# Will this change to a Trainium2 kernel pass its check?

The kernel runs 3 model parts in a row (fnetb, mingru, cerebras) on the 8 cores of one Trainium2 chip. It is written with Tile and Bass and kept as a source tree under src/, which a build step joins into one file. The check builds it, runs it in the instruction-level simulator with the race detector on, and compares the outputs with a reference. The source before the change passes.

## The change

~~~diff
--- a/src/cerebras/heads.py
+++ b/src/cerebras/heads.py
@@ -1,14 +1,13 @@
 from concourse import mybir
 from src.common import ring
 from src.common.ready import nudge
-from src.common.tick import wait, waits
+from src.common.tick import wait
 from src.cerebras.config import Q_BIAS
 IDENTITY = mybir.ActivationFunctionType.Identity
 def of_head(ap, i):
     return ap.rearrange("p (b h) -> p h b", h=3)[:, i]
 def query(core, ready):
     c, mem, order = core, core.mem, list(ready)
-    waits(c.PE, c.second_read)
     w = c.stream.use(*(f"cq{k}" for k in range(3)))
     for i in range(3):
         for k in order:
--- a/src/cerebras/mix.py
+++ b/src/cerebras/mix.py
@@ -1,23 +1,25 @@
 from src.common.tick import wait, waits
-def new(core, spread, valued):
+def new(core, spread):
     c, mem = core, core.mem
     wait(c.PE, c.dve, spread)
-    wait(c.PE, c.act, valued)
+    wait(c.PE, c.act, c.valued)
     for i in range(3):
         to = c.bank[1][:, 0:192].rearrange("p (b h) -> p h b", h=3)[:, i]
         ins = c.PE.matmul(to, lhsT=mem["new_v"][:, 128 * i : 128 * i + 128], rhs=mem["spread"][:, i, :], start=False, stop=i == 2, skip_group_check=True)
     return ins
-def cached(core, ready, add_new):
+def whole(core, ready, spread, receive):
     c, mem, out = core, core.mem, core.bank[1]
     order = [(i, half) for half in (0, 1) for i in (0, 1, 2)] + [(i, half) for i in range(3, 16) for half in (0, 1)]
     for i, half in order:
+        if (i, half) == (10, 0):
+            receive()
         wait(c.PE, c.dve, ready[half])
         waits(c.PE, c.stream.placed[f"value{i}"])
         for q in range(3 * i, 3 * i + 3):
             for s in (2 * half, 2 * half + 1):
                 lhsT, rhs = mem["values"][:, q, 128 * s : 128 * s + 128], mem["weights_t"][:, s, 4 * q : 4 * q + 4]
                 c.PE.matmul(out[:, 4 * q : 4 * q + 4], lhsT=lhsT, rhs=rhs, start=q == s == 0, stop=False, skip_group_check=True)
-    ins = add_new()
+    ins = new(c, spread)
     c.marks["mixed"] = c.pe, c.pe.by(ins)
     wait(c.DVE, *c.pe.now)
     v = c.dve.by(c.DVE.tensor_copy(mem["mix_t"][:], out[:, 0:192]))
--- a/src/cerebras/out.py
+++ b/src/cerebras/out.py
@@ -7,7 +7,7 @@
     wait(c.PE, c.pool, c.sliced)
     c.PE.matmul(out, lhsT=mem["ident"][:], rhs=mem["x_slice"][:], start=True, stop=False)
     c.PE.matmul(out, lhsT=mem["ones"][:], rhs=mem["o_bias"][:], start=False, stop=False)
-    warm(c, 40)
+    warm(c, 12)
     wait(c.PE, *c.links.mix.now)
     for head in range(12):
         g, i = divmod(head, 3)
--- a/src/cerebras/pair.py
+++ b/src/cerebras/pair.py
@@ -11,7 +11,6 @@
     wait(c.DVE, c.pe, k)
     piece = c.bank[3][:, 0:384].rearrange("p (i t) -> p i t", i=3)[:, :, 64:128]
     v = c.dve.by(c.DVE.tensor_copy(mem["k_out"][:].rearrange("p (i t) -> p i t", i=3), piece))
-    wait(c.POOL, *c.links.pair[4].now)
     wait(c.POOL, c.dve, v)
     c.links.to_pair(c.links.keys, c.links.sent, mem["k_in"][:], mem["k_out"][:])
     c.holds(c.dve, mem["k_out"], c.bank[3])
@@ -46,5 +45,5 @@
     ring.done(c, 4, c.act)
     c.holds(c.pe, *c.names("ident", "v_in"), c.bank[4])
     c.holds(c.act, mem["new_v"])
-    return c.act.n
+    c.valued = c.act.n
 
--- a/src/cerebras/plan.py
+++ b/src/cerebras/plan.py
@@ -4,8 +4,8 @@
     "quarter": ("const", 6624, (128, 192), BF),
     "flipped_keys": ("keys", 0, (128, 192, 128), BF), "values": ("values", 0, (128, 48, 512), BF),
     "row_in": ("act", 16896, (128, 768), BF), "rows_in": ("act", 23040, (128, 768), BF), "stat_in": ("act", 39584, (128, 8), F32),
-    "h_half": ("act", 6144, (128, 6, 128), BF), "gained": ("act", 7680, (128, 384), F32), "k_out": ("act", 9216, (128, 192), BF),
-    "k_in": ("act", 9600, (128, 192), BF), "v_out": ("act", 9984, (128, 384), BF), "v_in": ("act", 10752, (64, 384), BF),
+    "h_half": ("act", 10240, (128, 6, 128), BF), "gained": ("act", 1536, (128, 384), F32), "k_out": ("act", 11776, (128, 192), BF),
+    "k_in": ("act", 18432, (128, 192), BF), "v_out": ("act", 23040, (128, 384), BF), "v_in": ("act", 21696, (64, 384), BF),
     "all_mix": ("act", 26112, (128, 8, 192), BF),
     "all_x": ("act", 18432, (128, 8, 102), F32), "x_sent": ("act", 29600, (128, 102), F32), "h_t": ("act", 3072, (128, 12, 64), BF), "q_t": ("act", 4608, (128, 192), BF),
     "k_t": ("act", 4992, (128, 192), BF), "qk": ("act", 5376, (128, 192), F32), "new_v": ("act", 36608, (64, 384), BF),
--- a/src/common/shared.py
+++ b/src/common/shared.py
@@ -4,7 +4,7 @@
     "send": ("act", 12288, (128, 768), BF), "rows": ("act", 13824, (128, 768), BF), "keep": ("act", 15360, (128, 768), BF),
     **{f"recv{e}": ("act", 16896 + 1536 * e, (128, 768), BF) for e in range(4)},
     "stat": ("act", 39424, (128, 8), F32), "raw": ("act", 39456, (128, 12), F32), "spare": ("act", 39520, (128, 8), F32),
-    "recv4": ("act", 19968, (128, 768), BF), "own": ("act", 38528, (128, 2, 128), BF),
+    "recv4": ("act", 31584, (128, 768), BF), "own": ("act", 38528, (128, 2, 128), BF),
     "square_sums": ("act", 39552, (128, 2), F32), "diag": ("act", 13824, (128, 128), BF),
 }
 
--- a/src/plan.py
+++ b/src/plan.py
@@ -28,8 +28,8 @@
     rows.insert(rows.index(down[3]), lambda: core.stream.keep(DEEP))
     deep, shallow = (lambda: core.stream.keep(DEEP)), (lambda: core.stream.keep(DEPTH))
     rows += [*gates[1:3], shallow, *gates[3:], *keys(2, 4), *y, *o, *keys(4, 7), deep, *gated[:2], *early(0, 2), *keys(7, 10), *gated[2:], shallow]
-    rows += [*gated_down, *early(2, 4), deep, *early(4, 8), *keys(10, 14), shallow, *keys(14, 16), *later(8, 12), ("block sent",), *heads[:2], ("rows sent",)]
-    rows += [*heads[2:], *later(12, 16), *dense[:4]]
-    rows += [("mixed",), lambda: core.stream.cut_at(SHORT), *dense[4:7], ("summed",), *dense[7:9], lambda: core.stream.cut_at(RUN), *dense[9:]]
+    rows += [*keys(10, 14), *gated_down, deep, *early(2, 8), shallow, *keys(14, 16), *later(8, 12), ("block sent",), *heads[:2], ("rows sent",)]
+    rows += [*heads[2:], *later(12, 16), *dense[:7]]
+    rows += [("mixed",), lambda: core.stream.cut_at(SHORT), *dense[7:9], ("summed",), lambda: core.stream.cut_at(RUN), *dense[9:]]
     core.stream.list(rows)
 
--- a/src/schedule.py
+++ b/src/schedule.py
@@ -137,19 +137,20 @@
     summed = sums.receive(c, 3)
     rows = c.mem["rows"]
     a, d = sums.copy(c, 0, rows, [n for _, n in summed])
-    c.second = blocks.product(c, 1, counts)
+    c.gated = counts
     wait(c.POOL, *c.links.cast.now)
     wait(c.POOL, c.act, a)
     wait(c.POOL, c.dve, d)
     row_in, stat_in = c.mem["row_in"], c.mem["stat_in"][:, 0:4]
     own, other = (lambda t: lambda r: t[64 * (r % 2) : 64 * (r % 2) + 64]), (lambda t: lambda r: t[64 - 64 * (r % 2) : 128 - 64 * (r % 2)])
-    c.marks["rows sent"] = c.pool, c.links.fan_out(c.links.rows, (row_in[0:64], own(rows[:])))
+    c.links.fan_out(c.links.rows, (row_in[0:64], own(rows[:])))
+    c.marks["rows sent"] = c.pool, c.links.fan_out(c.links.others, (row_in[64:128], other(rows[:])))
     c.stream.pump()
     counted = norm.stats(c, [rows[:, 0:384], rows[:, 384:768]], cerebras.EPS, True, [(c.act, a), (c.dve, d)], quick=True)
     wait(c.POOL, *counted[1])
     stat = c.mem["stat"][:, 0:4]
-    v = c.links.fan_out(c.links.stats, (stat_in[0:64], own(stat)), await_=(c.links.rows, c.links.stats))
-    c.links.fan_out(c.links.others, (row_in[64:128], other(rows[:])), (stat_in[64:128], other(stat)))
+    c.links.fan_out(c.links.stats, (stat_in[0:64], own(stat)))
+    v = c.links.fan_out(c.links.others, (stat_in[64:128], other(stat)), await_=(c.links.rows, c.links.stats))
     c.holds(c.pool, *c.names("rows", "row_in", "stat", "stat_in"))
     c.holds(c.dve, rows)
     return v
@@ -166,8 +167,6 @@
     assert c.keys.n == BANKS
     c.stream.pump()
     normalized = intake.normalize(c, [(c.pool, arrived)], slice(0, 64))
-    a, d = sums.send(c, 4, c.second)
-    c.second_read = [(c.act, a), (c.dve, d)]
     warm(c, 24)
     ready = intake.flip(c, normalized)
     normalized = intake.normalize(c, [c.links.others.now], slice(64, 128))
@@ -177,9 +176,8 @@
     preload(c, F.Exp)
     scores.cached(c, c.keys, q, 0, 48)
     k = heads.key(c, half)
+    pair.send_key(c, k)
     residual(c)
-    pair.send_key(c, k)
-    blocks.second(c)
     scores.cached(c, c.keys, q, 48, 160)
     multiplied = scores.multiply(c, q, pair.receive_key(c))
     scored = scores.cached(c, c.keys, q, 160, 192)
@@ -189,12 +187,15 @@
     shared = lambda: pair.send_value(c, heads.value(c))
     d, a, spread = weights.rows(c, scored, new, shared)
     ready = weights.columns(c, d, a)
-    mixed = mix.cached(c, ready, lambda: mix.new(c, spread, pair.receive_value(c)))
+    mixed = mix.whole(c, ready, spread, lambda: pair.receive_value(c))
     preload(c, F.Sqrt)
     mix.exchange(c, mixed)
     c.stream.pump()
+    a, d = sums.send(c, 4, blocks.product(c, 1, c.gated))
+    c.second_read = [(c.act, a), (c.dve, d)]
 def dense_part(c):
     output.exchange(c, output.project(c))
+    blocks.second(c)
     c.stream.pump()
     c.holds(c.pool, *c.parts[0])
     wait(c.POOL, *c.dve.now)
~~~

## Review

The diff moves the second half of the gated product, sums.send 4 and blocks.second to later places in src/schedule.py, and moves several tiles of src/cerebras/plan.py. Which statements stand in src/schedule.py from the first changed hunk to the end of dense_part, and in which order did the old code run these sends and waits?

~~~text
$ cat -n src/schedule.py | sed -n '128,207p'
128	    counts = gated.up(c, mem["xt0"], ready)
129	    preload(c, F.Sqrt)
130	    c.stream.pump()
131	    sums.send(c, 3, blocks.product(c, 0, counts), s=0)
132	    c.marks["block sent"] = c.sum_sent
133	    c.stream.pump()
134	    c.keys.flip("adadadada")
135	    return counts
136	def hand_over(c, counts):
137	    summed = sums.receive(c, 3)
138	    rows = c.mem["rows"]
139	    a, d = sums.copy(c, 0, rows, [n for _, n in summed])
140	    c.second = blocks.product(c, 1, counts)
141	    wait(c.POOL, *c.links.cast.now)
142	    wait(c.POOL, c.act, a)
143	    wait(c.POOL, c.dve, d)
144	    row_in, stat_in = c.mem["row_in"], c.mem["stat_in"][:, 0:4]
145	    own, other = (lambda t: lambda r: t[64 * (r % 2) : 64 * (r % 2) + 64]), (lambda t: lambda r: t[64 - 64 * (r % 2) : 128 - 64 * (r % 2)])
146	    c.marks["rows sent"] = c.pool, c.links.fan_out(c.links.rows, (row_in[0:64], own(rows[:])))
147	    c.stream.pump()
148	    counted = norm.stats(c, [rows[:, 0:384], rows[:, 384:768]], cerebras.EPS, True, [(c.act, a), (c.dve, d)], quick=True)
149	    wait(c.POOL, *counted[1])
150	    stat = c.mem["stat"][:, 0:4]
151	    v = c.links.fan_out(c.links.stats, (stat_in[0:64], own(stat)), await_=(c.links.rows, c.links.stats))
152	    c.links.fan_out(c.links.others, (row_in[64:128], other(rows[:])), (stat_in[64:128], other(stat)))
153	    c.holds(c.pool, *c.names("rows", "row_in", "stat", "stat_in"))
154	    c.holds(c.dve, rows)
155	    return v
156	def residual(c):
157	    x_slice, row_in = c.mem["x_slice"], c.mem["row_in"]
158	    wait(c.POOL, *c.links.others.now)
159	    columns = lambda r, i: row_in[64 * i : 64 * i + 64, 192 * (r % 4) : 192 * (r % 4) + 192]
160	    c.sliced = c.links.put_in_order(c.links.slices, lambda h: x_slice[64 * h : 64 * h + 64, :], columns)
161	    c.holds(c.pool, row_in, x_slice)
162	def attention(c, arrived):
163	    mem = c.mem
164	    c.stream.pump()
165	    c.keys.flip("adadadada")
166	    assert c.keys.n == BANKS
167	    c.stream.pump()
168	    normalized = intake.normalize(c, [(c.pool, arrived)], slice(0, 64))
169	    a, d = sums.send(c, 4, c.second)
170	    c.second_read = [(c.act, a), (c.dve, d)]
171	    warm(c, 24)
172	    ready = intake.flip(c, normalized)
173	    normalized = intake.normalize(c, [c.links.others.now], slice(64, 128))
174	    warm(c, 6)
175	    q = heads.query(c, ready)
176	    half = intake.flip_others(c, normalized)
177	    preload(c, F.Exp)
178	    scores.cached(c, c.keys, q, 0, 48)
179	    k = heads.key(c, half)
180	    residual(c)
181	    pair.send_key(c, k)
182	    blocks.second(c)
183	    scores.cached(c, c.keys, q, 48, 160)
184	    multiplied = scores.multiply(c, q, pair.receive_key(c))
185	    scored = scores.cached(c, c.keys, q, 160, 192)
186	    new = scores.new(c, multiplied)
187	    c.stream.pump()
188	    scored = scores.copy(c, scored)
189	    shared = lambda: pair.send_value(c, heads.value(c))
190	    d, a, spread = weights.rows(c, scored, new, shared)
191	    ready = weights.columns(c, d, a)
192	    mixed = mix.cached(c, ready, lambda: mix.new(c, spread, pair.receive_value(c)))
193	    preload(c, F.Sqrt)
194	    mix.exchange(c, mixed)
195	    c.stream.pump()
196	def dense_part(c):
197	    output.exchange(c, output.project(c))
198	    c.stream.pump()
199	    c.holds(c.pool, *c.parts[0])
200	    wait(c.POOL, *c.dve.now)
201	    send_rows(c, 1, lambda r: c.mem["keep" if r % 2 else "rows"][:])
202	    warm(c, 90)
203	    ready = widen.flip(c, widen.normalize(c))
204	    preload(c, F.Gelu_apprx_tanh)
205	    warm(c, 12)
206	    dense.exchange(c, dense.shares(c, ready))
207	    c.holds(c.pool, *c.parts[1])
~~~

The lines show one fan_out on c.links.others with two pieces after the statistics, and the change makes it two fan_outs, the first before the statistics. Where in src/ are fan_out, put_in_order, to_pair, the links others, pair, mix and blocks.product, blocks.second and c.second_read defined or used?

~~~text
$ grep -rnE 'fan_out|put_in_order|to_pair|links\.(others|pair|mix|keys|slices)|second_read|blocks\.|c\.second|self\.(others|pair|rows|stats|mix)\b|c\.sent|def (product|second|send|receive|copy)\b' src
src/schedule.py:47:    blocks.mark_own(c)
src/schedule.py:131:    sums.send(c, 3, blocks.product(c, 0, counts), s=0)
src/schedule.py:140:    c.second = blocks.product(c, 1, counts)
src/schedule.py:146:    c.marks["rows sent"] = c.pool, c.links.fan_out(c.links.rows, (row_in[0:64], own(rows[:])))
src/schedule.py:151:    v = c.links.fan_out(c.links.stats, (stat_in[0:64], own(stat)), await_=(c.links.rows, c.links.stats))
src/schedule.py:152:    c.links.fan_out(c.links.others, (row_in[64:128], other(rows[:])), (stat_in[64:128], other(stat)))
src/schedule.py:158:    wait(c.POOL, *c.links.others.now)
src/schedule.py:160:    c.sliced = c.links.put_in_order(c.links.slices, lambda h: x_slice[64 * h : 64 * h + 64, :], columns)
src/schedule.py:169:    a, d = sums.send(c, 4, c.second)
src/schedule.py:170:    c.second_read = [(c.act, a), (c.dve, d)]
src/schedule.py:173:    normalized = intake.normalize(c, [c.links.others.now], slice(64, 128))
src/schedule.py:182:    blocks.second(c)
src/common/sums.py:2:def product(core, s, terms):
src/common/sums.py:12:def copy(core, s, out, counts):
src/common/sums.py:21:def send(core, e, counts, s=1):
src/common/sums.py:28:    c.sum_sent = c.pool, c.links.to_pair(c.links.pair[e], c.links.sent, into[:], out[:])
src/common/sums.py:31:def receive(core, e):
src/common/sums.py:33:    wait(c.PE, *c.links.pair[e].now)
src/common/sums.py:43:    c.links.to_pair(c.links.shared[e], c.links.lent, xt[:, 1], xt[:, 0])
src/common/stream.py:24:        self.rows, self.loads, self.by_name, self.next, self.head, self.issued = [], [], {}, 0, 0, 0
src/common/stream.py:30:                self.rows.append(row)
src/common/stream.py:37:            self.rows.append(load)
src/common/stream.py:45:        while self.next < len(self.rows) and self.write(self.rows[self.next]):
src/common/exchange.py:21:        self.pair, self.shared = ([tick(f"{n}{e}") for e in range(k)] for n, k in (("pair", 5), ("shared", 3)))
src/common/exchange.py:22:        self.ends, self.mix, self.x = (tick(n) for n in ("ends_in", "mix_in", "x_in"))
src/common/exchange.py:24:        self.rows, self.stats, self.slices = (tick(n) for n in ("rows_in", "stats_in", "slices_in"))
src/common/exchange.py:25:        self.others, self.keys, self.news = (tick(n) for n in ("others_in", "keys_in", "news_in"))
src/common/exchange.py:30:    def to_pair(self, arrived, read, theirs, mine):
src/common/exchange.py:69:    def fan_out(self, arrived, *pieces, await_=()):
src/common/exchange.py:71:        def send(arm, rank):
src/common/exchange.py:79:    def put_in_order(self, arrived, theirs, mine):
src/fnetb/down.py:2:def product(core, s, xt, ready):
src/fnetb/columns.py:2:def product(core, s, ready):
src/mingru/blocks.py:11:def product(core, b, counts):
src/mingru/blocks.py:23:def second(core):
src/mingru/blocks.py:25:    wait(c.DVE, *c.links.pair[4].now)
src/mingru/blocks.py:26:    waits(c.DVE, c.second_read)
src/mingru/out.py:2:def product(core, s, name, chunks, ready, bias=None):
src/mingru/carry.py:30:def receive(core):
src/cerebras/mix.py:32:    c.links.gather(c.links.mix, mem["all_mix"][:], mem["mix_t"][:], settle=False)
(47 lines in all)
~~~

The grep points to src/common/exchange.py lines 21 to 79 for the links, to src/common/sums.py lines 2 to 43 and to src/mingru/blocks.py lines 11 to 26. How do to_pair, fan_out and put_in_order count and wait on each arrival semaphore, so that two fan_outs on others still give the total the readers wait for?

~~~text
$ cat -n src/common/exchange.py | sed -n '14,93p'
14	    assert engines(to) == 8, to
15	    return to
16	class Links:
17	    def __init__(self, core):
18	        tick = lambda name: Tick(core.tc, name, fresh=True)
19	        self.core = core
20	        self.sent, self.lent, self.cast, self.read = (tick(n) for n in ("sent", "lent", "cast", "read"))
21	        self.pair, self.shared = ([tick(f"{n}{e}") for e in range(k)] for n, k in (("pair", 5), ("shared", 3)))
22	        self.ends, self.mix, self.x = (tick(n) for n in ("ends_in", "mix_in", "x_in"))
23	        self.shares = tick("shares_in")
24	        self.rows, self.stats, self.slices = (tick(n) for n in ("rows_in", "stats_in", "slices_in"))
25	        self.others, self.keys, self.news = (tick(n) for n in ("others_in", "keys_in", "news_in"))
26	        self.hello = tick("hello")
27	        self.root = [tick(f"root{i}") for i in range(3)]
28	        self.reads = dict.fromkeys(range(8), 0)
29	        self.waited = dict.fromkeys(range(8), 0)
30	    def to_pair(self, arrived, read, theirs, mine):
31	        c = self.core
32	        for arm in c.POOL.switch_core_id(n=ARMS):
33	            c.POOL.remote_dma(theirs, mine, arrived.sem, read.sem, **route(arm, arm.logical % 8 ^ 1))
34	        arrived.arrives(16)
35	        read.arrives(16)
36	        return c.pool.by(c.POOL.nop())
37	    def gather(self, arrived, theirs, mine, settle=True, pattern="R p f -> S p R f"):
38	        c, G = self.core, self.core.POOL
39	        G.remote_dma_broadcast_einops(theirs, mine, arrived.sem, self.cast.sem, repeat=pattern)
40	        self.cast.arrives(G.remote_dma_broadcast_local_sem_inc)
41	        arrived.arrives(16)
42	        if settle:
43	            wait(G, *self.cast.now)
44	        c.pool.by(G.nop())
45	    def deal(self, arrived, theirs, mine):
46	        c, G = self.core, self.core.POOL
47	        G.remote_dma_broadcast_einops(theirs, mine, arrived.sem, self.cast.sem, rearrange="R p (S f) -> S p R f")
48	        self.cast.arrives(G.remote_dma_broadcast_local_sem_inc)
49	        arrived.arrives(16)
50	        wait(G, *self.cast.now)
51	        c.pool.by(G.nop())
52	    def arms(self, send, landed=None, settle=True):
53	        c, after = self.core, dict(self.reads)
54	        for arm in c.POOL.switch_core_id(n=ARMS):
55	            rank = arm.logical % 8
56	            after[rank] = self.reads[rank] + send(arm, rank)
57	            if landed:
58	                if settle and after[rank] > self.waited[rank]:
59	                    c.POOL.wait_ge(self.read.sem, after[rank])
60	                landed(rank)
61	        self.reads = after
62	        if landed and settle:
63	            self.waited = dict(after)
64	        return c.pool.by(c.POOL.nop())
65	    def transfer(self, arm, rank, arrived, theirs, mine, by=route):
66	        to = by(arm, rank)
67	        self.core.POOL.remote_dma(theirs, mine, arrived.sem, self.read.sem, **to)
68	        return engines(to)
69	    def fan_out(self, arrived, *pieces, await_=()):
70	        G, transfer = self.core.POOL, self.transfer
71	        def send(arm, rank):
72	            to = range(rank, 8, 2) if rank < 2 else ()
73	            return sum(transfer(arm, r, arrived, theirs, mine(r), share_out) for theirs, mine in pieces for r in to)
74	        def landed(rank):
75	            for tick in await_:
76	                G.wait_ge(tick.sem, 8)
77	        arrived.arrives(8 * len(pieces))
78	        return self.arms(send, landed if await_ else None, settle=False)
79	    def put_in_order(self, arrived, theirs, mine):
80	        send = lambda arm, rank: sum(self.transfer(arm, rank, arrived, theirs(rank % 2 ^ i), mine(rank, i)) for i in (0, 1))
81	        return self.arms(send, lambda rank: self.core.POOL.wait_ge(arrived.sem, 32))
82	    def to_root(self, i, theirs, mine):
83	        G, arrived = self.core.POOL, self.root[i]
84	        send = lambda arm, rank: self.transfer(arm, 0, arrived, theirs(rank), mine(rank))
85	        return self.arms(send, lambda rank: G.wait_ge(arrived.sem, 96) if rank == 0 else None)
86	    def greet(self, after):
87	        c, t = self.core, self.core.mem["hello"]
88	        v = c.dve.by(c.DVE.memset(t[:, 0:8], 0.0))
89	        wait(c.POOL, c.dve, v)
90	        wait(c.POOL, *after)
91	        send = lambda arm, rank: self.transfer(arm, rank ^ 1, self.hello, t[:, 8:16], t[:, 0:8])
92	        self.arms(send, lambda rank: c.POOL.wait_ge(self.hello.sem, 16))
93	        c.holds(c.dve, t)
~~~

The earlier grep points to src/mingru/blocks.py lines 11 to 26, where second waits on the pair link 4 and on c.second_read. Which tiles and PSUM banks do product and second read and write, and which waits order them on each engine?

~~~text
$ cat -n src/mingru/blocks.py | sed -n '1,60p'
1	from concourse import bass, mybir
2	from src.common import sums
3	from src.common.tick import wait, waits
4	ADD = mybir.AluOpType.add
5	def mark_own(core):
6	    c, own, ident = core, core.mem["own"], core.mem["ident"]
7	    v = c.dve.by(c.DVE.memset(own[:], 0.0))
8	    wait(c.DVE, c.dve, v)
9	    c.dve.by(c.DVE.tensor_copy(own[:].rearrange("p b t -> p (b t)")[:, bass.ds(c.slots[0][0], 128)], ident[:]))
10	    c.holds(c.dve, own, ident)
11	def product(core, b, counts):
12	    c, mem = core, core.mem
13	    w, terms = c.stream.use(*(f"md{k}" for k in range(4))), []
14	    for f in range(8):
15	        rhs = lambda h, f=f: w[f // 2][:, f % 2, 384 * h : 384 * h + 384]
16	        terms.append((mem["hidden"][:, f, 128 * b : 128 * b + 128], rhs, (c.dve, counts[f // 2, 1])))
17	    terms.append((mem["own"][:, b, :], lambda h: mem["keep"][:, 384 * h : 384 * h + 384], c.owned))
18	    done = sums.product(c, b, terms)
19	    c.holds(c.pe, *c.names("hidden", "own", "keep"))
20	    if b:
21	        c.stream.free(*(f"md{k}" for k in range(4)))
22	    return done
23	def second(core):
24	    c, mem = core, core.mem
25	    wait(c.DVE, *c.links.pair[4].now)
26	    waits(c.DVE, c.second_read)
27	    c.dve.by(c.DVE.tensor_tensor(mem["keep"][:], mem["send"][:], mem["recv4"][:], op=ADD))
28	    c.holds(c.dve, *c.names("keep", "send", "recv4"))
~~~

The exchange lines show that each fan_out piece adds 8 engine arrivals, so two fan_outs on others total 16 and .now stands at 16 for both readers; blocks.py shows product reading hidden, own and keep and freeing md0 to md3. The tile moves now matter: which tiles lie in the act region of src/cerebras/plan.py?

~~~text
$ cat -n src/cerebras/plan.py | sed -n '1,40p'
1	from src.common.arena import BF, F32
2	TENSORS = {
3	    "v_bias": ("const", 5440, (1, 384), BF), "o_bias": ("const", 6208, (1, 192), BF), "ones32": ("const", 6592, (128, 1), F32),
4	    "quarter": ("const", 6624, (128, 192), BF),
5	    "flipped_keys": ("keys", 0, (128, 192, 128), BF), "values": ("values", 0, (128, 48, 512), BF),
6	    "row_in": ("act", 16896, (128, 768), BF), "rows_in": ("act", 23040, (128, 768), BF), "stat_in": ("act", 39584, (128, 8), F32),
7	    "h_half": ("act", 6144, (128, 6, 128), BF), "gained": ("act", 7680, (128, 384), F32), "k_out": ("act", 9216, (128, 192), BF),
8	    "k_in": ("act", 9600, (128, 192), BF), "v_out": ("act", 9984, (128, 384), BF), "v_in": ("act", 10752, (64, 384), BF),
9	    "all_mix": ("act", 26112, (128, 8, 192), BF),
10	    "all_x": ("act", 18432, (128, 8, 102), F32), "x_sent": ("act", 29600, (128, 102), F32), "h_t": ("act", 3072, (128, 12, 64), BF), "q_t": ("act", 4608, (128, 192), BF),
11	    "k_t": ("act", 4992, (128, 192), BF), "qk": ("act", 5376, (128, 192), F32), "new_v": ("act", 36608, (64, 384), BF),
12	    "spread": ("act", 37376, (64, 3, 64), BF), "scores": ("act", 0, (128, 192), F32), "weights": ("act", 768, (64, 384), BF),
13	    "fourfold": ("act", 23040, (64, 3, 4, 128), BF), "weights_t": ("act", 34656, (128, 4, 192), BF), "mix_t": ("act", 36192, (128, 192), BF),
14	    "x_own": ("act", 37760, (128, 192), F32), "end_bias": ("act", 30368, (1, 192), BF),
15	    "x_slice": ("act", 30752, (128, 192), BF), "peak": ("act", 31136, (64, 16), F32), "y_own": ("act", 31200, (128, 192), BF),
16	    "wide_rows": ("act", 31584, (128, 1536), BF), "h2_t": ("act", 0, (128, 12, 128), BF), "hidden3": ("act", 3072, (128, 6, 128), BF),
17	    "shares": ("act", 6144, (128, 1536), BF), "came": ("act", 9216, (128, 8, 192), BF),
18	}
19	def by_fours(source):
20	    return source.rearrange("b h s e -> (b h s e)").rearrange("(q p x) -> p q x", p=128, x=512)
21	def keys(ins, first, last):
22	    source = by_fours(ins["cerebras_k_past"])
23	    return [(f"key{i}", source[:, 3 * i : 3 * i + 3, :], (128, 3, 512), 2) for i in range(first, last)]
24	def values(ins, tensor, first, last, key):
25	    source = by_fours(ins["cerebras_v_past"])
26	    return [(f"value{i}", source[:, 3 * i : 3 * i + 3, :], tensor, tensor[:, 3 * i : 3 * i + 3, :], key) for i in range(first, last)]
27	def heads(ins):
28	    chunks = lambda name, c: ins[f"cerebras_w_{name}"].rearrange("(k c p) d -> k p c d", p=128, c=c)
29	    return [(f"c{n}{k}", chunks(n, 2 * u)[k], (128, 2 * u, 384), u) for n, u in (("q", 2), ("k", 1), ("v", 1)) for k in range(3)]
30	def dense(ins):
31	    up = ins["cerebras_w_up"].rearrange("(k c p) d -> k p c d", p=128, c=2)
32	    down = ins["cerebras_w_down"]
33	    rows = [("co", ins["cerebras_w_o"].rearrange("(c p) d -> p c d", p=128), (128, 12, 192), 3)]
34	    return rows + [(f"cu{k}", up[k], (128, 2, 768), 2) for k in range(6)] + [(f"cd{k}", down[128 * k : 128 * k + 128, :], (128, 1536), 2) for k in range(6)]
~~~

The diff places tiles at act offsets 1536, 10240, 11776, 18432, 21696, 23040 and 31584 and product(c, 1) now reads hidden late. Which other tiles of src/ are placed in act, and at what offsets and sizes?

~~~text
$ grep -rnE '"act", ?[0-9(]' src
src/common/shared.py:3:    "xt0": ("act", 0, (128, 2, 6, 128), BF), "xt1": ("act", 3072, (128, 2, 6, 128), BF), "hidden": ("act", 6144, (128, 12, 256), BF),
src/common/shared.py:4:    "send": ("act", 12288, (128, 768), BF), "rows": ("act", 13824, (128, 768), BF), "keep": ("act", 15360, (128, 768), BF),
src/common/shared.py:5:    **{f"recv{e}": ("act", 16896 + 1536 * e, (128, 768), BF) for e in range(4)},
src/common/shared.py:6:    "stat": ("act", 39424, (128, 8), F32), "raw": ("act", 39456, (128, 12), F32), "spare": ("act", 39520, (128, 8), F32),
src/common/shared.py:7:    "recv4": ("act", 19968, (128, 768), BF), "own": ("act", 38528, (128, 2, 128), BF),
src/common/shared.py:8:    "square_sums": ("act", 39552, (128, 2), F32), "diag": ("act", 13824, (128, 128), BF),
src/fnetb/plan.py:7:    "wide": ("values", LATER + 9216, (128, 768), F32), "gain_row": ("act", 23040, (1, 768), BF), "bias_row": ("act", 24576, (1, 768), BF),
src/mingru/plan.py:10:    "step_t": ("act", 35680, (12, 128), F32), "steps_t": ("act", 31584, (96, 2, 128), F32), "picked": ("act", 32608, (96, 128), F32), "opened": ("act", 3072, (128, 2, 256), BF),
src/cerebras/plan.py:6:    "row_in": ("act", 16896, (128, 768), BF), "rows_in": ("act", 23040, (128, 768), BF), "stat_in": ("act", 39584, (128, 8), F32),
src/cerebras/plan.py:7:    "h_half": ("act", 6144, (128, 6, 128), BF), "gained": ("act", 7680, (128, 384), F32), "k_out": ("act", 9216, (128, 192), BF),
src/cerebras/plan.py:8:    "k_in": ("act", 9600, (128, 192), BF), "v_out": ("act", 9984, (128, 384), BF), "v_in": ("act", 10752, (64, 384), BF),
src/cerebras/plan.py:9:    "all_mix": ("act", 26112, (128, 8, 192), BF),
src/cerebras/plan.py:10:    "all_x": ("act", 18432, (128, 8, 102), F32), "x_sent": ("act", 29600, (128, 102), F32), "h_t": ("act", 3072, (128, 12, 64), BF), "q_t": ("act", 4608, (128, 192), BF),
src/cerebras/plan.py:11:    "k_t": ("act", 4992, (128, 192), BF), "qk": ("act", 5376, (128, 192), F32), "new_v": ("act", 36608, (64, 384), BF),
src/cerebras/plan.py:12:    "spread": ("act", 37376, (64, 3, 64), BF), "scores": ("act", 0, (128, 192), F32), "weights": ("act", 768, (64, 384), BF),
src/cerebras/plan.py:13:    "fourfold": ("act", 23040, (64, 3, 4, 128), BF), "weights_t": ("act", 34656, (128, 4, 192), BF), "mix_t": ("act", 36192, (128, 192), BF),
src/cerebras/plan.py:14:    "x_own": ("act", 37760, (128, 192), F32), "end_bias": ("act", 30368, (1, 192), BF),
src/cerebras/plan.py:15:    "x_slice": ("act", 30752, (128, 192), BF), "peak": ("act", 31136, (64, 16), F32), "y_own": ("act", 31200, (128, 192), BF),
src/cerebras/plan.py:16:    "wide_rows": ("act", 31584, (128, 1536), BF), "h2_t": ("act", 0, (128, 12, 128), BF), "hidden3": ("act", 3072, (128, 6, 128), BF),
src/cerebras/plan.py:17:    "shares": ("act", 6144, (128, 1536), BF), "came": ("act", 9216, (128, 8, 192), BF),
~~~

The first grep points to src/common/sums.py lines 2 to 43 for product, copy, send and receive. Which banks does product write, what does send wait on before it overwrites the send tile, and does it guard the partner's recv4?

~~~text
$ cat -n src/common/sums.py | sed -n '1,60p'
1	from src.common.tick import wait
2	def product(core, s, terms):
3	    c, counts = core, []
4	    for h in (0, 1):
5	        for i, (lhsT, rhs, ready) in enumerate(terms):
6	            if ready:
7	                wait(c.PE, *ready)
8	            ins = c.PE.matmul(c.bank[2 * s + h][:, 0:384], lhsT=lhsT, rhs=rhs(h), start=i == 0, stop=i == len(terms) - 1)
9	        counts.append(c.pe.by(ins))
10	    c.holds(c.pe, c.bank[2 * s], c.bank[2 * s + 1])
11	    return counts
12	def copy(core, s, out, counts):
13	    c = core
14	    wait(c.ACT, c.pe, counts[0])
15	    a = c.act.by(c.ACT.copy(out[:, 0:384], c.bank[2 * s][:, 0:384]))
16	    wait(c.DVE, c.pe, counts[1])
17	    d = c.dve.by(c.DVE.tensor_copy(out[:, 384:768], c.bank[2 * s + 1][:, 0:384]))
18	    c.holds(c.act, out, c.bank[2 * s])
19	    c.holds(c.dve, out, c.bank[2 * s + 1])
20	    return a, d
21	def send(core, e, counts, s=1):
22	    c, out, into = core, core.mem["send"], core.mem[f"recv{e}"]
23	    for eng in (c.ACT, c.DVE):
24	        wait(eng, *c.links.sent.now)
25	    a, d = copy(c, s, out, counts)
26	    wait(c.POOL, c.act, a)
27	    wait(c.POOL, c.dve, d)
28	    c.sum_sent = c.pool, c.links.to_pair(c.links.pair[e], c.links.sent, into[:], out[:])
29	    c.holds(c.pool, into, out)
30	    return a, d
31	def receive(core, e):
32	    c, counts, came = core, [], core.mem[f"recv{e}"]
33	    wait(c.PE, *c.links.pair[e].now)
34	    for h in (0, 1):
35	        ins = c.PE.matmul(c.bank[h][:, 0:384], lhsT=c.mem["ident"][:], rhs=came[:, 384 * h : 384 * h + 384], start=False, stop=True, skip_group_check=True)
36	        counts.append((c.pe, c.pe.by(ins)))
37	    c.holds(c.pe, came, c.mem["ident"], c.bank[0], c.bank[1])
38	    return counts
39	def share(core, e, xt, ready):
40	    c = core
41	    for tick, n in ready:
42	        wait(c.POOL, tick, n)
43	    c.links.to_pair(c.links.shared[e], c.links.lent, xt[:, 1], xt[:, 0])
44	    c.holds(c.pool, xt)
45	    return [ready, [c.links.shared[e].now]]
~~~

sums.py lines 21 to 30 show send waiting on the local semaphores and giving recv4 no wait of its own; recv4 at 31584 with 1536 bytes covers steps_t (31584) and picked (32608) of src/mingru/plan.py line 10. The first grep named src/mingru/carry.py line 30. Which engines write and read steps_t and picked there, and what orders them before later work?

~~~text
$ cat -n src/mingru/carry.py | sed -n '1,60p'
1	from concourse import bass, mybir
2	from src.common.tick import wait
3	A = mybir.AluOpType
4	def in_order(core, tile, width):
5	    flat, places = tile[:].rearrange("p s c -> p (s c)"), core.places
6	    return flat[:, bass.ds(places.first[width], width)], flat[:, bass.ds(places.second[width], width)]
7	def join(core, v):
8	    c, V, step = core, core.DVE, core.mem["step"]
9	    first, second = in_order(c, c.mem["last"], 12)
10	    two = lambda ap: ap.rearrange("p (k f) -> p k f", k=2)
11	    wait(V, c.dve, v)
12	    v = c.dve.by(V.tensor_tensor(two(step[:]), two(first), second[:, 6:12].unsqueeze(1).broadcast_to([128, 2, 6]), op=A.mult))
13	    wait(V, c.dve, v)
14	    v = c.dve.by(V.tensor_tensor(step[:, 0:6], step[:, 0:6], second[:, 0:6], op=A.add))
15	    c.holds(c.dve, step, c.mem["last"])
16	    return v
17	def exchange(core, v):
18	    c, mem, bank = core, core.mem, core.bank[0]
19	    wait(c.PE, c.dve, v)
20	    w = c.pe.by(c.PE.transpose(bank[0:12, 0:128], mem["step"][:], mem["ident32"][:]))
21	    wait(c.DVE, c.pe, w)
22	    v = c.dve.by(c.DVE.tensor_copy(mem["step_t"][:], bank[0:12, 0:128]))
23	    c.DVE.memset(mem["joined"][:], 0.0)
24	    c.cleared = c.dve.by(c.DVE.memset(mem["steps_t"][:, 0, :], 0.0))
25	    wait(c.POOL, c.dve, v)
26	    c.links.gather(c.links.ends, mem["steps_t"][:, 1, :], mem["step_t"][:], False, "R p f -> S (R p) f")
27	    c.holds(c.pe, *c.names("step", "ident32"), bank)
28	    c.holds(c.dve, mem["step_t"])
29	    c.holds(c.pool, mem["step_t"])
30	def receive(core):
31	    c, mem, bank = core, core.mem, core.bank[0]
32	    wait(c.ACT, c.dve, c.cleared)
33	    c.ACT.wait_ge(c.links.ends.sem, c.late.count)
34	    steps = mem["steps_t"][:].rearrange("p s f -> p (s f)")[:, bass.ds(c.late.column, 128)]
35	    wait(c.PE, c.act, c.act.by(c.ACT.copy(mem["picked"][:], steps)))
36	    v = c.pe.by(c.PE.transpose(bank[:, 0:96], mem["picked"][:], mem["ident32"][0:96, 0:96]))
37	    c.holds(c.pe, mem["picked"], mem["ident32"], bank)
38	    c.holds(c.act, mem["steps_t"], mem["picked"])
39	    c.holds(c.dve, mem["steps_t"])
40	    return v
41	def combine(core, received):
42	    c, V, out, joined = core, core.DVE, core.mem["carries"], core.mem["joined"]
43	    steps = c.bank[0][:, 0:72].rearrange("p (g h k) -> p h k g", g=3, h=2)
44	    wait(V, c.pe, received)
45	    for k in (0, 1):
46	        to = joined[:, k, :].rearrange("p (h f g) -> p h f g", h=2, g=4)[:, :, :, 1:4]
47	        v = c.dve.by(V.tensor_copy(to, steps[:, :, 6 * k : 6 * k + 6]))
48	    wait(V, c.dve, v)
49	    v = c.dve.by(V.tensor_tensor_scan(out[:], joined[:, 1, :], joined[:, 0, :], 0.0, op0=A.mult, op1=A.add))
50	    wait(V, c.dve, v)
51	    entering = out[:, bass.ds(c.places.entering, 6, step=4)]
52	    first, second = in_order(c, c.mem["carry"], 6)
53	    ends, _ = in_order(c, c.mem["last"], 12)
54	    V.tensor_copy(first, entering)
55	    v = c.dve.by(V.tensor_tensor(second, entering, ends[:, 6:12], op=A.mult))
56	    wait(V, c.dve, v)
57	    v = c.dve.by(V.tensor_tensor(second, second, ends[:, 0:6], op=A.add))
58	    c.holds(c.dve, out, joined, *c.names("carry", "last"), c.bank[0])
59	    return v
~~~

carry.py line 33 waits on c.links.ends only up to c.late.count while line 34 picks a column of steps_t, so a core with a small count may go on before every gathered piece has landed in steps_t, and partner writes to recv4 now hit these bytes. What values do late and places take per core, and who else waits on links.ends, links.mix and links.cast?

~~~text
$ grep -rnE 'late\b|[Ll]ate\(|links\.(ends|mix|cast)\b|carry\.(exchange|receive|combine)|ends\.sem|mix\.sem|hand_over\(|attention\(|dense_part\(|"steps_t"|"recv4"|"opened"' src
src/schedule.py:25:        attention(c, hand_over(c, gated_part(c)))
src/schedule.py:26:        dense_part(c)
src/schedule.py:108:    carry.exchange(c, joined)
src/schedule.py:110:    c.late = Late(c.ACT, c.rank_on_act)
src/schedule.py:113:    received = carry.receive(c)
src/schedule.py:115:    counts = trail.trail(c, carry.combine(c, received), prepared)
src/schedule.py:136:def hand_over(c, counts):
src/schedule.py:141:    wait(c.POOL, *c.links.cast.now)
src/schedule.py:162:def attention(c, arrived):
src/schedule.py:196:def dense_part(c):
src/common/shared.py:7:    "recv4": ("act", 19968, (128, 768), BF), "own": ("act", 38528, (128, 2, 128), BF),
src/common/held.py:16:        late = (rank + 6) // 8
src/common/held.py:17:        self.count, self.column = held(eng, late * 16, 16), held(eng, late * 128, 128)
src/mingru/plan.py:10:    "step_t": ("act", 35680, (12, 128), F32), "steps_t": ("act", 31584, (96, 2, 128), F32), "picked": ("act", 32608, (96, 128), F32), "opened": ("act", 3072, (128, 2, 256), BF),
src/mingru/up.py:20:            a = c.act.by(c.ACT.activation(mem["opened"][:, r, :], bank[:, 0:256], SILU))
src/mingru/up.py:22:            ins = c.DVE.tensor_tensor(mem["hidden"][:, 2 * p : 2 * p + 2, bass.ds(c.slots[0][slot], 128)], two(bank[:, 256:512]), two(mem["opened"][:, r, :]), op=A.mult)
src/mingru/up.py:27:    c.holds(c.act, mem["opened"], *c.bank[4:8])
src/mingru/up.py:28:    c.holds(c.dve, mem["opened"], mem["hidden"])
src/mingru/blocks.py:27:    c.dve.by(c.DVE.tensor_tensor(mem["keep"][:], mem["send"][:], mem["recv4"][:], op=ADD))
src/mingru/blocks.py:28:    c.holds(c.dve, *c.names("keep", "send", "recv4"))
src/mingru/carry.py:24:    c.cleared = c.dve.by(c.DVE.memset(mem["steps_t"][:, 0, :], 0.0))
src/mingru/carry.py:26:    c.links.gather(c.links.ends, mem["steps_t"][:, 1, :], mem["step_t"][:], False, "R p f -> S (R p) f")
src/mingru/carry.py:33:    c.ACT.wait_ge(c.links.ends.sem, c.late.count)
src/mingru/carry.py:34:    steps = mem["steps_t"][:].rearrange("p s f -> p (s f)")[:, bass.ds(c.late.column, 128)]
src/mingru/carry.py:38:    c.holds(c.act, mem["steps_t"], mem["picked"])
src/mingru/carry.py:39:    c.holds(c.dve, mem["steps_t"])
src/cerebras/mix.py:30:    wait(c.POOL, *c.links.ends.now)
src/cerebras/mix.py:32:    c.links.gather(c.links.mix, mem["all_mix"][:], mem["mix_t"][:], settle=False)
src/cerebras/out.py:11:    wait(c.PE, *c.links.mix.now)
~~~

held.py line 16 makes late 0 on ranks 0 and 1 and 1 elsewhere, so ranks 0 and 1 skip ends until mix.py line 30 waits on their own POOL; a rank 1 write into rank 0's recv4 stays open. Next, v_out now begins at fourfold's offset 23040: where are the moved tiles used, and what awaits the value send?

~~~text
$ grep -rnE 'fourfold|v_out|"v_in|k_in"|k_out|links\.(sent|news|keys)|shared\(|h_half|gained"|mem\["wide_rows|c\.bank\[[23]\]|def (rows|columns|send_value|receive_value|send_key|receive_key|normalize|flip)' src/cerebras
src/cerebras/mix.py:29:    waits(c.POOL, [c.links.sent.now, c.links.lent.now])
src/cerebras/intake.py:6:def normalize(core, arrived, at):
src/cerebras/intake.py:15:def flip(core, counts):
src/cerebras/intake.py:34:def flip_others(core, counts):
src/cerebras/intake.py:35:    c, mem, out, bank = core, core.mem, core.mem["h_half"], core.bank[0][:, 0:384].rearrange("p (i t) -> p i t", i=6)
src/cerebras/intake.py:45:    scaled = mem["gained"][:].rearrange("p (i t) -> p i t", i=6)
src/cerebras/intake.py:50:    c.holds(c.dve, *c.names("h_t", "h_half", "gained", "cols"), c.bank[0])
src/cerebras/widen.py:6:def normalize(core):
src/cerebras/widen.py:7:    c, mem, x, rows = core, core.mem, core.mem["all_x"], core.mem["wide_rows"]
src/cerebras/widen.py:20:def flip(core, ready):
src/cerebras/widen.py:26:            ins = c.PE.matmul(c.bank[j][:, 128 * i : 128 * i + 128], lhsT=mem["wide_rows"][:, at : at + 128], rhs=mem["ident"][:], start=True, stop=True)
src/cerebras/plan.py:7:    "h_half": ("act", 6144, (128, 6, 128), BF), "gained": ("act", 7680, (128, 384), F32), "k_out": ("act", 9216, (128, 192), BF),
src/cerebras/plan.py:8:    "k_in": ("act", 9600, (128, 192), BF), "v_out": ("act", 9984, (128, 384), BF), "v_in": ("act", 10752, (64, 384), BF),
src/cerebras/plan.py:13:    "fourfold": ("act", 23040, (64, 3, 4, 128), BF), "weights_t": ("act", 34656, (128, 4, 192), BF), "mix_t": ("act", 36192, (128, 192), BF),
src/cerebras/weights.py:7:def rows(core, scored, new, meanwhile):
src/cerebras/weights.py:12:        ins = c.PE.transpose(c.bank[3][0:64, 128 * i : 128 * i + 128], lhsT, mem["ident32"][:])
src/cerebras/weights.py:15:    r = softmax.exponentials(c, c.bank[3][0:64, 0:384], c.bank[2][0:64, 0:3], mem["weights"], peak, ready, SCALE)
src/cerebras/weights.py:19:    out, source = mem["fourfold"], mem["weights"][:].rearrange("p (i s n) -> p i s n", i=3, s=4)
src/cerebras/weights.py:31:    c.holds(c.pe, *c.names("scores", "ident32"), c.bank[3])
src/cerebras/weights.py:32:    c.holds(c.act, mem["weights"], peak, out, c.bank[3])
src/cerebras/weights.py:33:    c.holds(c.dve, mem["weights"], peak, out, *c.names("spread", "ident"), c.bank[2], c.bank[3])
src/cerebras/weights.py:35:def columns(core, d, a):
src/cerebras/weights.py:40:    for half, bank in enumerate((c.bank[0], c.bank[3])):
src/cerebras/weights.py:44:                ins = c.PE.matmul(to, lhsT=mem["fourfold"][:, i, 2 * half + s, :], rhs=mem["ident"][0:64, 0:64], start=True, stop=True)
src/cerebras/weights.py:48:    c.holds(c.pe, *c.names("fourfold", "ident"), c.bank[0], c.bank[3])
src/cerebras/weights.py:49:    c.holds(c.dve, *c.names("weights_t", "quarter"), c.bank[0], c.bank[3])
src/cerebras/scores.py:33:        ins = c.PE.matmul(c.bank[2][0:64, i : i + 1], lhsT=lhsT, rhs=mem["ones32"][:], start=True, stop=True)
src/cerebras/scores.py:35:    c.holds(c.pe, *c.names("qk", "ones32"), c.bank[2])
src/cerebras/heads.py:17:            ins = c.PE.matmul(c.bank[2][:, 64 * i : 64 * i + 64], lhsT=lhsT, rhs=mem["h_t"][:, k, :], start=first, stop=last)
src/cerebras/heads.py:23:        ins = c.ACT.activation(of_head(mem["q_t"][:], i), c.bank[2][:, 64 * i : 64 * i + 64], IDENTITY, bias=c.columns.col(Q_BIAS, i), scale=1.0)
src/cerebras/heads.py:25:    c.holds(c.pe, mem["h_t"], c.bank[2])
src/cerebras/heads.py:26:    c.holds(c.act, mem["q_t"], mem["cols"], c.bank[2])
src/cerebras/heads.py:35:            ins = c.PE.matmul(c.bank[3][:, 128 * i : 128 * i + 128], lhsT=lhsT, rhs=mem["h_half"][:, k, :], start=i == k == 0, stop=i == 2 and k == 5, skip_group_check=True)
src/cerebras/heads.py:38:    c.holds(c.pe, mem["h_half"], c.bank[3])
src/cerebras/heads.py:45:        ins = c.PE.matmul(out, lhsT=mem["h_half"][:, k, :], rhs=w[k // 2][:, k % 2, :], start=k == 0, stop=k == 5, skip_group_check=True)
src/cerebras/heads.py:50:    c.holds(c.pe, *c.names("h_half", "ones", "v_bias"), c.bank[4])
src/cerebras/pair.py:9:def send_key(core, k):
src/cerebras/pair.py:12:    piece = c.bank[3][:, 0:384].rearrange("p (i t) -> p i t", i=3)[:, :, 64:128]
src/cerebras/pair.py:13:    v = c.dve.by(c.DVE.tensor_copy(mem["k_out"][:].rearrange("p (i t) -> p i t", i=3), piece))
src/cerebras/pair.py:16:    c.links.to_pair(c.links.keys, c.links.sent, mem["k_in"][:], mem["k_out"][:])
(58 lines in all)
~~~

The lines put fourfold in weights.py 19 to 48, on partitions 0 to 63, and did not show what awaits the value send, pair.py's value part having been cut off. Which part of v_out is sent and when is meanwhile called, and how large is the ring that must hold md0 to md3 past the heads loads, with which depth limits?

~~~text
$ grep -rnE 'meanwhile|mem\["v_|v_out|links\.news|tensor_copy\(out|ACT\.copy\(out\[:, i|DEEP|DEPTH|SHORT|RUN\b|RING|units|gated_down|assert |def (free|use|keep|cut_at|write|place|holds|tile|__getitem__)\b' src
src/schedule.py:166:    assert c.keys.n == BANKS
src/common/sums.py:17:    d = c.dve.by(c.DVE.tensor_copy(out[:, 384:768], c.bank[2 * s + 1][:, 0:384]))
src/common/arena.py:11:    def place(self, name, region, offset, shape, dtype=BF):
src/common/arena.py:16:        assert offset + n <= size, (name, offset + n, size)
src/common/arena.py:17:        assert offset % 32 == 0, name
src/common/arena.py:24:    def __getitem__(self, name):
src/common/core.py:29:    def holds(self, tick, *tensors):
src/common/core.py:30:        assert tick.n > tick.base, tick.name
src/common/stream.py:3:UNIT, UNITS, DEPTH, DEEP = 1536, REGION["ring"][1] // 1536, 6, 9
src/common/stream.py:4:RUN, SHORT = 1536, 512
src/common/stream.py:18:    def __init__(self, name, source, shape, units, at):
src/common/stream.py:19:        self.name, self.source, self.shape, self.units, self.at = name, source, shape, units, at
src/common/stream.py:23:        self.core, self.ticks = core, [Tick(core.tc, f"load{i}") for i in range(DEEP)]
src/common/stream.py:25:        self.flown, self.run, self.depth = [], RUN, DEPTH
src/common/stream.py:32:            name, source, shape, units = row
src/common/stream.py:33:            if self.head % UNITS + units > UNITS:
src/common/stream.py:35:            load = Load(name, source, shape, units, self.head)
src/common/stream.py:36:            self.head += units
src/common/stream.py:40:    def cut_at(self, run):
src/common/stream.py:42:    def keep(self, depth):
src/common/stream.py:47:    def write(self, row):
src/common/stream.py:65:            tick = self.ticks[len(self.flown) % DEEP]
src/common/stream.py:75:        over = [x for x in self.loads[:i] if x.at < load.at + load.units - UNITS and x.at + x.units > load.at - UNITS]
src/common/stream.py:82:    def use(self, *names):
src/common/stream.py:85:            assert load.tensor is not None, f"{load.name} has not been issued: its place is still taken"
src/common/stream.py:90:    def free(self, *names):
src/common/exchange.py:14:    assert engines(to) == 8, to
src/fnetb/tokens.py:19:            c.DVE.tensor_copy(out[:, j, 0:256], bank[:, 0:256])
src/plan.py:4:from src.common.stream import DEEP, DEPTH, RUN, SHORT
src/plan.py:10:def place(core):
src/plan.py:25:    gated, gated_down, heads, dense = mingru.up(ins), mingru.down(ins), cerebras.heads(ins), cerebras.dense(ins)
src/plan.py:28:    rows.insert(rows.index(down[3]), lambda: core.stream.keep(DEEP))
src/plan.py:29:    deep, shallow = (lambda: core.stream.keep(DEEP)), (lambda: core.stream.keep(DEPTH))
src/plan.py:31:    rows += [*gated_down, *early(2, 4), deep, *early(4, 8), *keys(10, 14), shallow, *keys(14, 16), *later(8, 12), ("block sent",), *heads[:2], ("rows sent",)]
src/plan.py:33:    rows += [("mixed",), lambda: core.stream.cut_at(SHORT), *dense[4:7], ("summed",), *dense[7:9], lambda: core.stream.cut_at(RUN), *dense[9:]]
src/cerebras/intake.py:42:    c.DVE.tensor_copy(out[:, :, 0:64], mem["h_t"][:, bass.ds(c.places.first[6], 6), :])
src/cerebras/plan.py:8:    "k_in": ("act", 9600, (128, 192), BF), "v_out": ("act", 9984, (128, 384), BF), "v_in": ("act", 10752, (64, 384), BF),
src/cerebras/weights.py:7:def rows(core, scored, new, meanwhile):
src/cerebras/weights.py:16:    meanwhile()
src/cerebras/scores.py:7:    assert keys.n == BANKS
(49 lines in all)
~~~

weights.py calls meanwhile on line 16, ahead of fourfold; the lines did not show which part of v_out is sent, so that stays open. stream.py line 3 takes its unit count from REGION["ring"], and line 11 of src/common/arena.py places the tiles. How large is the ring, and does placing a tile such as h_half inside hidden's last bytes demand that hidden be released?

~~~text
$ cat -n src/common/arena.py | sed -n '1,50p'
1	from concourse import mybir
2	BF, F32 = mybir.dt.bfloat16, mybir.dt.float32
3	REGION = {"const": (0, 7168), "keys": (7168, 49152), "values": (56320, 49152), "ring": (105472, 67584), "act": (173056, 39744)}
4	END = 212800
5	class Arena:
6	    def __init__(self, nc):
7	        self.nc, self.base = nc, -(-nc.sbuf_base // 32) * 32
8	        nc.alloc_sbuf_tensor("arena", [128, END], mybir.dt.uint8)
9	        self.banks = [nc.alloc_psum_tensor(f"bank{i}", [128, 512], F32) for i in range(8)]
10	        self.at = {}
11	    def place(self, name, region, offset, shape, dtype=BF):
12	        start, size = REGION[region]
13	        n = 2 if dtype == BF else 4
14	        for d in shape[1:]:
15	            n *= d
16	        assert offset + n <= size, (name, offset + n, size)
17	        assert offset % 32 == 0, name
18	        t = self.nc.alloc_sbuf_tensor_at(name, list(shape), dtype, offset=self.base + start + offset)
19	        self.at[name] = t
20	        return t
21	    def plan(self, table):
22	        for name, row in table.items():
23	            self.place(name, *row)
24	    def __getitem__(self, name):
25	        return self.at[name]
~~~

arena.py line 3 gives the ring 67584 bytes, 44 units of 1536, and line 18 places each tile at its region's start plus its offset. The open v_out and fourfold overlap and the stream order stay unclosed. Does the simulator report the rank 0 conflict between recv4 and the ends broadcast into steps_t?

## Verdict

1. The change delays product(c, 1), sums.send 4 and blocks.second until after mixing, and moves recv4 from act 19968 to 31584.
2. recv4 spans 31584 to 33120: steps_t takes 31584 to 32608 (96 x 2 x 128 F32, 1024 bytes per partition), picked the rest. arena.py line 18 places each tile by address.
3. carry.py line 26 broadcasts every core's step_t into steps_t. held.py line 16 makes late 0 on ranks 0 and 1, so carry.py line 33 does not hold them for arrivals.
4. mix.py line 30 waits on the core's own ends. Rank 1's wait there proves arrivals at rank 1, not at rank 0; rank 1 then sends into rank 0's recv4. Key and value exchanges link ranks 0 and 1, not the landings from ranks 2 to 7. The old recv4 did not share these bytes. This weighs most: two remote writes to rank 0 lack an order.
5. others: two fan_outs of 8 arrivals total 16, and .now comes after both; closed by exchange.py line 77.
6. product reads hidden f 0 to 7, bytes 6144 to 10240, and h_half starts at 10240; closed.
7. Ring: 44 units; md0 to md3 stay longer. Loads were not fully followed; open, likely fits.
8. v_out meets fourfold at 23040; meanwhile runs earlier. The sent partitions were not read; open, likely 64 to 127.
9. Likely result: a race on rank 0.

Forecast: data race.

## The check

~~~text
tile_stack_fnetb_mingru_cerebras.py: 53 modules, 1888 lines
E   concourse.bass_interp.WorkerRaceCondition: Worker process crashed during simulation: 1 (exit code 1), 2 (exit code 1)
E   Worker 1 raised bass_rust.RaceCondition: Multi-core race on timed_kernel/recv4_115: prior op issued by core 5, current op issued by core 1 (detected on core 0)
E   WRITE(timed_kernel/recv4_115) without proper synchronization with prior op WRITE(timed_kernel/steps_t_143) that updates ends_in to 2, but this WRITE only waited on ends_in >= 0.
E   Prior Instruction I-3414 :  PL RemoteDMABroadcastHostgenTriggerAnt wait:S[dve]>=73 out=[dt.float32@timed_kernel/steps_t_143_set+128:[[256, 96], [1, 128]]] in=[dt.float32@timed_kernel/step_t_142_set:[[128, 12], [1, 128]]] contiguous_bytes=512 remote_sem=137 remote_sem_name=ends_in local_sem_update=SyncUpdate(sync_type='semaphore', id=127, ant_name='cast', update_mode='sem-add-imm', update_value=16, update_reg=None) src_stride_d=0 src_stride_i=262144 src_stride_j=0 dst_stride_s=3145728 dst_stride_i=262144 dst_stride_j=0 dim_i=12 dim_j=1 dst_shared=False cce=0 cce_dtype=0 replica_group_size=8 port_peer_only=False  layer=timed_kernel
E   Current Instruction I-8280 :  PL RemoteDMAHostgenTriggerAnt out=[dt.bfloat16@timed_kernel/recv4_115_set:[[768, 128], [1, 768]]] in=[dt.bfloat16@timed_kernel/send_105_set:[[768, 128], [1, 768]]] local_sem_update=SyncUpdate(sync_type='semaphore', id=125, ant_name='sent', update_mode='sem-add-imm', update_value=16, update_reg=None) dma_engine_masks=[65535] alu_ops=[0] n_srcs=[1] n_dsts=[1] dst_core_ids=[4] dst_routing_ids=[0] dst_write_sems=[133] dst_write_sem_names=['pair4'] src_core_ids=[256] src_read_sems=[256] src_read_sem_names=['']  layer=timed_kernel
E   Prior WRITE AP: PhysicalAccessPattern(ap=[[256, 12], [1, 128]], offset=15488, dtype=dt.float32, dynamic_ap_info=None, memref='timed_kernel/steps_t_143', memsetref='timed_kernel/steps_t_143_set', shape_register=None, bass_ap=None)
E   Current WRITE AP: PhysicalAccessPattern(ap=[[768, 128], [1, 768]], offset=0, dtype=dt.bfloat16, dynamic_ap_info=None, memref='timed_kernel/recv4_115', memsetref='timed_kernel/recv4_115_set', shape_register=None, bass_ap=None)
E   Shadow view of prior WRITE:892
E   Shadow view of current WRITE:2147
E   Prior Instruction Traceback:
E     File "test_sim_stack_fnetb_mingru_cerebras.py", line 1161, in test_tile_stack_fnetb_mingru_cerebras
E       _rtest()
E     File "test_sim_stack_fnetb_mingru_cerebras.py", line 867, in test_tile_stack_fnetb_mingru_cerebras
E       _ret = tile_stack_fnetb_mingru_cerebras_kernel(tc, ins, outs)
E     File "src/main.py:17, in tile_stack_fnetb_mingru_cerebras_kernel
E       schedule__run(tc, ins, outs)
E     File "src/schedule.py:24, in schedule__run
E       schedule__gates_part(c)
E     File "src/schedule.py:108, in schedule__gates_part
E       mingru_carry__exchange(c, joined)
E     File "src/mingru/carry.py:26, in mingru_carry__exchange
E       c.links.gather(c.links.ends, mem["steps_t"][:, 1, :], mem["step_t"][:], False, "R p f -> S (R p) f")
E     File "src/common/exchange.py:39, in gather
E       G.remote_dma_broadcast_einops(theirs, mine, arrived.sem, self.cast.sem, repeat=pattern)
E     File "concourse/bass.py", line 830, in remote_dma_broadcast_einops
E   Current Instruction Traceback:
E     File "test_sim_stack_fnetb_mingru_cerebras.py", line 1161, in test_tile_stack_fnetb_mingru_cerebras
E       _rtest()
E     File "test_sim_stack_fnetb_mingru_cerebras.py", line 867, in test_tile_stack_fnetb_mingru_cerebras
E       _ret = tile_stack_fnetb_mingru_cerebras_kernel(tc, ins, outs)
E     File "src/main.py:17, in tile_stack_fnetb_mingru_cerebras_kernel
E       schedule__run(tc, ins, outs)
E     File "src/schedule.py:25, in schedule__run
E       schedule__attention(c, schedule__hand_over(c, schedule__gated_part(c)))
E     File "src/schedule.py:194, in schedule__attention
E       a, d = common_sums__send(c, 4, mingru_blocks__product(c, 1, c.gated))
E     File "src/common/sums.py:28, in common_sums__send
E       c.sum_sent = c.pool, c.links.to_pair(c.links.pair[e], c.links.sent, into[:], out[:])
E     File "src/common/exchange.py:33, in to_pair
E       c.POOL.remote_dma(theirs, mine, arrived.sem, read.sem, **common_exchange__route(arm, arm.logical % 8 ^ 1))
E   (The other workers' errors are in this exception's `raised`, and on stderr.)
1 failed
~~~

## Finding the cause

The detector names the forecast conflict: on core 0, core 5's ends write to steps_t and core 1's write to recv4 lack an order. A wait on ends before core 0's own key send could pass that order to core 1. What do send_key, receive_key, send_value and receive_value in src/cerebras/pair.py wait on, and which partitions of v_out go out?

~~~text
$ cat -n src/cerebras/pair.py | sed -n '1,50p'
1	from src.common import ring
2	from src.common.tick import wait
3	from src.cerebras.config import K_BIAS
4	from src.cerebras.heads import of_head
5	from concourse import mybir
6	A = mybir.AluOpType
7	def own(bank):
8	    return bank[:, 0:384].rearrange("p (i t) -> p i t", i=3)[:, :, 0:64]
9	def send_key(core, k):
10	    c, mem = core, core.mem
11	    wait(c.DVE, c.pe, k)
12	    piece = c.bank[3][:, 0:384].rearrange("p (i t) -> p i t", i=3)[:, :, 64:128]
13	    v = c.dve.by(c.DVE.tensor_copy(mem["k_out"][:].rearrange("p (i t) -> p i t", i=3), piece))
14	    wait(c.POOL, c.dve, v)
15	    c.links.to_pair(c.links.keys, c.links.sent, mem["k_in"][:], mem["k_out"][:])
16	    c.holds(c.dve, mem["k_out"], c.bank[3])
17	    c.holds(c.pool, *c.names("k_in", "k_out"))
18	def receive_key(core):
19	    c, mem = core, core.mem
20	    wait(c.PE, *c.links.keys.now)
21	    wait(c.PE, *c.dve.now)
22	    v = c.pe.by(c.PE.matmul(own(c.bank[3]), lhsT=mem["ident"][:], rhs=mem["k_in"][:].rearrange("p (i t) -> p i t", i=3), start=False, stop=True, skip_group_check=True))
23	    wait(c.DVE, c.pe, v)
24	    for i in range(3):
25	        ins = c.DVE.tensor_scalar(of_head(mem["k_t"][:], i), own(c.bank[3])[:, i, :], c.columns.col(K_BIAS, i), None, op0=A.add)
26	    c.holds(c.pe, *c.names("ident", "k_in"), c.bank[3])
27	    c.dve.by(ins)
28	    c.holds(c.dve, mem["k_t"], mem["cols"], c.bank[3])
29	    return c.dve.n
30	def send_value(core, v):
31	    c, mem = core, core.mem
32	    wait(c.ACT, c.pe, v)
33	    a = c.act.by(c.ACT.copy(mem["v_out"][64:128, :], c.bank[4][64:128, 0:384]))
34	    wait(c.POOL, c.act, a)
35	    c.links.to_pair(c.links.news, c.links.sent, mem["v_in"][:], mem["v_out"][64:128, :])
36	    c.holds(c.act, mem["v_out"], c.bank[4])
37	    c.holds(c.pool, *c.names("v_in", "v_out"))
38	def receive_value(core):
39	    c, mem, out = core, core.mem, core.bank[4][0:64, 0:384]
40	    wait(c.PE, *c.links.news.now)
41	    wait(c.PE, *c.act.now)
42	    v = c.pe.by(c.PE.matmul(out, lhsT=mem["ident"][0:64, 0:64], rhs=mem["v_in"][:], start=False, stop=True, skip_group_check=True))
43	    wait(c.ACT, c.pe, v)
44	    c.act.by(c.ACT.copy(mem["new_v"][:], out))
45	    ring.done(c, 4, c.act)
46	    c.holds(c.pe, *c.names("ident", "v_in"), c.bank[4])
47	    c.holds(c.act, mem["new_v"])
48	    c.valued = c.act.n
~~~

pair.py line 35 sends v_out[64:128] only, so fourfold on partitions 0 to 63 does not meet it. receive_value makes PE wait on news, ahead of product(c, 1) and its send. Do the other workers in check.log report the same pair of tiles or a further conflict?

~~~text
$ grep -rnE 'RaceCondition|without proper synchronization|SemaphoreRace|potentially conflicting|uninitialized' check.log
31:bass_rust.RaceCondition: Multi-core race on timed_kernel/recv4_115: prior op issued by core 1, current op issued by core 0 (detected on core 1)
95:bass_rust.RaceCondition: Multi-core race on timed_kernel/recv4_115: prior op issued by core 5, current op issued by core 1 (detected on core 0)
157:E   concourse.bass_interp.WorkerRaceCondition: Worker process crashed during simulation: 1 (exit code 1), 2 (exit code 1)
158:E   Worker 1 raised bass_rust.RaceCondition: Multi-core race on timed_kernel/recv4_115: prior op issued by core 5, current op issued by core 1 (detected on core 0)
159:E   WRITE(timed_kernel/recv4_115) without proper synchronization with prior op WRITE(timed_kernel/steps_t_143) that updates ends_in to 2, but this WRITE only waited on ends_in >= 0.
~~~

The fix under study adds a wait of POOL on ends in send_value, while mix.exchange has the same wait later. How does wait in src/common/tick.py treat an engine, a tick and a count, and does now carry the full arrival count of ends?

~~~text
$ cat -n src/common/tick.py | sed -n '1,60p'
1	class Tick:
2	    def __init__(self, tc, name, fresh=False):
3	        self.sem = tc.alloc_semaphore(name, fresh=fresh)
4	        self.name, self.n, self.base, self.seen = name, 0, 0, {}
5	    def by(self, ins, k=1):
6	        ins.then_inc(self.sem, k)
7	        self.n += k
8	        return self.n
9	    def arrives(self, k):
10	        self.n += k
11	        return self.n
12	    @property
13	    def now(self):
14	        return self, self.n
15	def wait(eng, tick, value):
16	    if value > max(tick.base, tick.seen.get(id(eng), 0)):
17	        eng.wait_ge(tick.sem, value - tick.base)
18	        tick.seen[id(eng)] = value
19	def waits(eng, pairs):
20	    for tick, value in pairs:
21	        wait(eng, tick, value)
~~~

check.log shows both workers with a race on recv4, steps_t being named for worker 1, and tick.py makes wait add a wait_ge once per engine and value, so an earlier wait on ends replaces the one in mix.py. wide_rows (31584) covers recv4's new bytes, read by DVE in blocks.second. Which engines write wide_rows in src/cerebras/widen.py, and do they wait for that DVE read?

~~~text
$ cat -n src/cerebras/widen.py | sed -n '1,40p'
1	from src.common import norm
2	from src.common.arena import BF
3	from src.common.flip import gained
4	from src.common.tick import wait
5	from src.cerebras.config import EPS, MLP_BIAS, MLP_GAIN
6	def normalize(core):
7	    c, mem, x, rows = core, core.mem, core.mem["all_x"], core.mem["wide_rows"]
8	    for eng in (c.DVE, c.ACT):
9	        wait(eng, *c.links.x.now)
10	    ready = norm.aggregate(c, x[:, :, 96:102], EPS, True, quick=True)
11	    wait(c.ACT, *ready[1])
12	    wait(c.DVE, *ready[0])
13	    ready = []
14	    for j, (scale, tick) in enumerate([(norm.on_dve, c.dve)] * 3 + [(norm.on_act, c.act)]):
15	        to = rows[:, 384 * j : 384 * j + 384].rearrange("p (r d) -> p r d", r=2)
16	        ready.append((tick, scale(c, to, x[:, 2 * j : 2 * j + 2, 0:96].bitcast(BF), True)))
17	    for tick in (c.dve, c.act):
18	        c.holds(tick, x, rows, mem["stat"])
19	    return ready
20	def flip(core, ready):
21	    c, mem, flipped, came = core, core.mem, {}, {}
22	    for j in (0, 3, 1, 2):
23	        wait(c.PE, *ready[j])
24	        for i in range(3):
25	            at = 384 * j + 128 * i
26	            ins = c.PE.matmul(c.bank[j][:, 128 * i : 128 * i + 128], lhsT=mem["wide_rows"][:, at : at + 128], rhs=mem["ident"][:], start=True, stop=True)
27	        flipped[j] = c.pe.by(ins)
28	    for j in (0, 3, 1, 2):
29	        eng, tick = (c.ACT, c.act) if j >= 2 else (c.DVE, c.dve)
30	        wait(eng, c.pe, flipped[j])
31	        for i in range(3):
32	            k = 3 * j + i
33	            ins = gained(c, j >= 2, mem["h2_t"][:, k, :], c.bank[j][:, 128 * i : 128 * i + 128], c.columns.col(MLP_GAIN, k), c.columns.col(MLP_BIAS, k))
34	            came[k] = (tick, tick.by(ins))
35	        c.holds(tick, mem["h2_t"], mem["cols"], c.bank[j])
36	    c.holds(c.pe, *c.names("wide_rows", "ident"), *c.bank[0:4])
37	    return {k: came[k] for pair in zip((9, 10, 11, 6, 7, 8), range(6)) for k in pair}
~~~

widen.py lines 10 and 11 make ACT wait on an aggregate result, likely a DVE count issued after blocks.second, before line 16 writes wide_rows. The patch makes each core wait for its own ends ahead of its value send. Does the partner's recv4 write then gain the order with every ends write on both core 0 and core 1?

The detector names recv4 on cores 0 and 1; on core 0 the partner's write by sums.py line 28 has no order with core 5's ends broadcast into steps_t (carry.py line 26). The change moved recv4 to act 31584, the bytes of steps_t and picked. With late 0, ranks 0 and 1 skip the arrivals in carry.py line 33. mix.exchange waits for the core's own ends only after the value exchange, so a core can finish that wait and send into its partner's recv4 while the partner's ends are still unproven. No arrival that the sender waits on carries the partner's wait. The receiving core can pass on the order by a wait before its value send, because the sender's PE waits for that value in receive_value, ahead of product(c, 1).

~~~diff
--- a/src/cerebras/pair.py
+++ b/src/cerebras/pair.py
@@ -31,6 +31,7 @@
     c, mem = core, core.mem
     wait(c.ACT, c.pe, v)
     a = c.act.by(c.ACT.copy(mem["v_out"][64:128, :], c.bank[4][64:128, 0:384]))
+    wait(c.POOL, *c.links.ends.now)
     wait(c.POOL, c.act, a)
     c.links.to_pair(c.links.news, c.links.sent, mem["v_in"][:], mem["v_out"][64:128, :])
     c.holds(c.act, mem["v_out"], c.bank[4])
~~~

The check likely passes. Each core's POOL waits for all 16 ends arrivals before its value send, and the partner's PE waits for that value before product and sums.send 4, so the recv4 write follows every steps_t write on the receiving core.

~~~text
tile_stack_fnetb_mingru_cerebras.py: 53 modules, 1889 lines
E   concourse.bass_interp.WorkerRaceCondition: Worker process crashed during simulation: 2 (exit code 1), 3 (exit code 1), 5 (exit code 1), 6 (exit code 1), 7 (exit code 1), 8 (exit code 1)
E   Worker 2 raised bass_rust.SemaphoreRace: Pool (I-11877) clears semaphore 125:sent from 112 to 0 but is not ordered after these increments of it, which may then land after it:
E     Pool (I-8280) (incremented it to 112)
E   (The other workers' errors are in this exception's `raised`, and on stderr.)
1 failed
~~~

The recv4 race is gone from the output; worker 2 now reports that POOL clears sent from 112 to 0 unordered with instruction I-8280, the recv4 send of the first report. Do the other workers report the same semaphore, or further ones that lost a wait?

~~~text
$ grep -rnE 'Race|clears semaphore|incremented it|Error|without proper' check.log
29:bass_rust.SemaphoreRace: Pool (I-11877) clears semaphore 125:sent from 112 to 0 but is not ordered after these increments of it, which may then land after it:
44:bass_rust.SemaphoreRace: Pool (I-11877) clears semaphore 125:sent from 112 to 0 but is not ordered after these increments of it, which may then land after it:
59:bass_rust.SemaphoreRace: Pool (I-11877) clears semaphore 125:sent from 112 to 0 but is not ordered after these increments of it, which may then land after it:
74:bass_rust.SemaphoreRace: Pool (I-11877) clears semaphore 125:sent from 112 to 0 but is not ordered after these increments of it, which may then land after it:
89:bass_rust.SemaphoreRace: Pool (I-11877) clears semaphore 125:sent from 112 to 0 but is not ordered after these increments of it, which may then land after it:
104:bass_rust.SemaphoreRace: Pool (I-11877) clears semaphore 125:sent from 112 to 0 but is not ordered after these increments of it, which may then land after it:
119:E   concourse.bass_interp.WorkerRaceCondition: Worker process crashed during simulation: 2 (exit code 1), 3 (exit code 1), 5 (exit code 1), 6 (exit code 1), 7 (exit code 1), 8 (exit code 1)
120:E   Worker 2 raised bass_rust.SemaphoreRace: Pool (I-11877) clears semaphore 125:sent from 112 to 0 but is not ordered after these increments of it, which may then land after it:
121:E     Pool (I-8280) (incremented it to 112)
~~~

The diff calls sums.send 4 after mix.exchange, which itself waits on sent.now. Where else in src/ are sent, lent, sum_sent or the semaphores' clear handled, so that the last sent count can be seen as waited on or not?

~~~text
$ grep -rnE 'links\.(sent|lent|read)\b|sum_sent|clear|\.base\b|parts\[' src
src/schedule.py:37:    v = c.links.to_root(i, lambda r: c.parts[i][r // 2][128 * (r % 2) : 128 * (r % 2) + 128, :], mine)
src/schedule.py:39:    c.holds(c.pool, *c.names("keep", "rows"), *c.parts[i])
src/schedule.py:132:    c.marks["block sent"] = c.sum_sent
src/schedule.py:200:    c.holds(c.pool, *c.parts[0])
src/schedule.py:208:    c.holds(c.pool, *c.parts[1])
src/common/sums.py:24:        wait(eng, *c.links.sent.now)
src/common/sums.py:28:    c.sum_sent = c.pool, c.links.to_pair(c.links.pair[e], c.links.sent, into[:], out[:])
src/common/sums.py:43:    c.links.to_pair(c.links.shared[e], c.links.lent, xt[:, 1], xt[:, 0])
src/common/flip.py:21:        wait(eng, *c.links.lent.now)
src/common/arena.py:7:        self.nc, self.base = nc, -(-nc.sbuf_base // 32) * 32
src/common/arena.py:18:        t = self.nc.alloc_sbuf_tensor_at(name, list(shape), dtype, offset=self.base + start + offset)
src/common/core.py:30:        assert tick.n > tick.base, tick.name
src/common/core.py:40:            t.base, t.seen = t.n, {}
src/common/core.py:48:            self.done.setdefault((tick.sem, n - tick.base), []).append(t[:])
src/common/core.py:50:            if t.n > t.base:
src/common/core.py:51:                self.done.setdefault((t.sem, t.n - t.base), [])
src/common/tick.py:4:        self.name, self.n, self.base, self.seen = name, 0, 0, {}
src/common/tick.py:16:    if value > max(tick.base, tick.seen.get(id(eng), 0)):
src/common/tick.py:17:        eng.wait_ge(tick.sem, value - tick.base)
src/mingru/carry.py:24:    c.cleared = c.dve.by(c.DVE.memset(mem["steps_t"][:, 0, :], 0.0))
src/mingru/carry.py:32:    wait(c.ACT, c.dve, c.cleared)
src/cerebras/mix.py:31:    waits(c.POOL, [c.links.sent.now, c.links.lent.now])
src/cerebras/pair.py:15:    c.links.to_pair(c.links.keys, c.links.sent, mem["k_in"][:], mem["k_out"][:])
src/cerebras/pair.py:36:    c.links.to_pair(c.links.news, c.links.sent, mem["v_in"][:], mem["v_out"][64:128, :])
~~~

check.log gives sent alone, at 112, on six workers, and the grep shows mix.py line 31 waiting on sent.now before sums.py line 28 adds the last 16. The patch adds a POOL wait on sent.now beside blocks.second in dense_part. Does that order the clear after the last send on each core?

The detector says POOL clears sent from 112 to 0 unordered with the increment of the recv4 send (I-8280 on worker 2). Each to_pair that is given sent as its read semaphore adds 16 to it by exchange.py line 35. mix.py line 31 makes POOL wait on sent.now inside mix.exchange. Before the change sums.send 4 ran at the start of attention, so that wait covered it. The change placed sums.send 4 after mix.exchange, and sums.py line 24 waits on sent before a send, not after it. The last 16 therefore had no wait. The pair 4 wait of blocks.py line 25 proves the partner's send, not the own one.

~~~diff
--- a/src/schedule.py
+++ b/src/schedule.py
@@ -196,6 +196,7 @@
 def dense_part(c):
     output.exchange(c, output.project(c))
     blocks.second(c)
+    wait(c.POOL, *c.links.sent.now)
     c.stream.pump()
     c.holds(c.pool, *c.parts[0])
     wait(c.POOL, *c.dve.now)
~~~

The check likely passes. POOL waits for the full sent count, 112, in dense_part after its last increment was issued, and POOL itself performs the clear later, so the clear follows each increment. The ends wait in send_value stays as it is.

~~~text
tile_stack_fnetb_mingru_cerebras.py: 53 modules, 1890 lines
Relative error of output 0 in the simulator: 3.646e-03
Relative error of output 1 in the simulator: 6.559e-03
Relative error of output 2 in the simulator: 7.595e-03
1 passed
~~~

The fix was run again with one part left out at a time (lines of the changed kernel):
- src/cerebras/pair.py:34: needed; without it: E   concourse.bass_interp.WorkerRaceCondition: Worker process crashed during simulation: 1 (exit code 1), 2 (exit code 1)
- src/schedule.py:199: needed; without it: E   concourse.bass_interp.WorkerRaceCondition: Worker process crashed during simulation: 2 (exit code 1), 3 (exit code 1), 4 (exit code 1), 5 (exit code 1), 6 (exit code 1), 7 (exit code 1)

## Why

The change moved recv4 to act 31584, over steps_t and picked. With late 0, carry.py line 33 asks no ends arrivals of ranks 0 and 1, and the ends wait in mix.exchange covers a core's own arrivals, not its partner's. On core 0 the check reported a RaceCondition between core 1's recv4 write and core 5's steps_t write; for core 1 the printed lines name no second tile. Without the ends wait in send_value, the final fix crashed again on workers 1 and 2.

The first try overlooked sent: sums.send 4 now followed the sent wait in mix.exchange, so its 16 had no wait before POOL's clear, as SemaphoreRace showed.

In these runs recv4 over steps_t raced while the receiver waited on ends after its value send, and no longer once it waited before.

Read before the verdict: src/schedule.py:128-207, src/common/exchange.py:14-93, src/mingru/blocks.py:1-60, src/cerebras/plan.py:1-40, src/common/sums.py:1-60, src/mingru/carry.py:1-60, src/common/arena.py:1-50.
